# Will this change to a Trainium2 kernel pass its check?

The kernel runs 3 model parts in a row (nemotron, olmoe, olmo) on the 8 cores of one Trainium2 chip. It is written with Tile and Bass and kept as a source tree under src/, which a build step joins into one file. The check builds it, runs it in the instruction-level simulator with the race detector on, and compares the outputs with a reference. The source before the change passes.

## The change

~~~diff
--- a/src/olmo/plan.py
+++ b/src/olmo/plan.py
@@ -22,8 +22,8 @@
     "const": Span(R4, 9216, "e.expand", "o.finish"),
     "small": Span(R6, 5984, "e.expand", "o.finish"),
 }
-SHORT = ("xt", "v", "t", "kt", "et", "mixt", "mt", "hidt", "warm")
-LONG = ("qk", "ss", "col", "rot", "s", "mix", "den", "gain", "y", "x1", "gu", "z", "sum")
+SHORT = ("xt", "qk", "ss", "col", "rot", "v", "t", "kt", "et", "mixt", "mt", "hidt", "warm")
+LONG = ("s", "mix", "den", "gain", "y", "x1", "gu", "z", "sum")
 BANKS = {
     "short": (0, 1, 2), **dict.fromkeys(SHORT, "short"),
     "long": (3, 4, 5, 6, 7), **dict.fromkeys(LONG, "long"),
--- a/src/olmo/scores.py
+++ b/src/olmo/scores.py
@@ -6,14 +6,14 @@
     L.kt_slots = [area.slots(NT, [128, NJ, 128], BF16, "kt") for area in (L.sb.kt_even, L.sb.kt_odd)]
     L.kt = [keys_transpose(L, g) for g in range(NT)]
 def all_scores(L):
-    open_scores(L)
+    for g in range(NT, NG):
+        if g == 2 * NT - 1:
+            finish_qk(L)
+        L.kt.append(keys_transpose(L, g))
+        if g % NT == NT - 1:
+            scores(L, g // NT - 1)
+    scores(L, NR - 1)
     project_v(L)
-    for rnd in range(1, NR):
-        L.kt += [keys_transpose(L, g) for g in range(NT * rnd, NT * (rnd + 1))]
-        if rnd == 1:
-            finish_qk(L)
-        scores(L, rnd - 1)
-    scores(L, NR - 1)
 def keys_transpose(L, g):
     kt = next(L.kt_slots[g // NT % 2])
     in_banks(L, "kt", kt[:], 4 if g == NG - 1 else 8, transposed(L, L.w["k_past"][g]), BF16)
--- a/src/olmo/values.py
+++ b/src/olmo/values.py
@@ -3,15 +3,18 @@
 from src.common.norms import times
 from src.common.pe import accumulate, by_dve, in_banks, transposed
 from src.common.softmax import exp_rows
-from src.olmo.config import B, GP, HD, HL, NG, NJ1, PAIRS, SCALE
+from src.olmo.config import B, GP, HD, HL, NG, NJ, NJ1, PAIRS, SCALE
 def mix(L, meanwhile):
     softmax(L)
     transpose_weights(L)
+    L.ps_mix = L.ps("mix", [128, PAIRS])
     for g in range(NG):
-        weighted_values(L, g)
+        weighted_values(L, g, L.w["v_past"][g], range(NJ), start=True, stop=False)
         if g == 3:
             denominators(L)
             meanwhile()
+    for g in range(NG):
+        weighted_values(L, g, [L.v_new[:, g, :]], [NJ], start=False, stop=True)
     mix_to_rows(L)
 def softmax(L):
     nc, tile = L.nc, L.sb.weights.tile
@@ -42,12 +45,10 @@
     nc.tensor.matmul(ps[:], L.c.ones_f[:], diag[:], start=True, stop=True)
     L.rden = tile([128, PAIRS], F32, "rden")
     nc.vector.tensor_copy(L.rden[:], ps[:])
-def weighted_values(L, g):
-    if g == 0:
-        L.ps_mix = L.ps("mix", [128, PAIRS])
+def weighted_values(L, g, values, slots, **flags):
     cols = slice(g * GP, (g + 1) * GP)
-    values = [*L.w["v_past"][g], L.v_new[:, g, :]]
-    accumulate(L.nc, L.ps_mix[:, cols], ((v, L.et[:, j, cols]) for j, v in enumerate(values)))
+    pairs = ((v, L.et[:, j, cols]) for v, j in zip(values, slots))
+    accumulate(L.nc, L.ps_mix[:, cols], pairs, skip_group_check=True, **flags)
 def mix_to_rows(L):
     nc, tile = L.nc, L.sb.weights.tile
     mt = tile([128, HL, B], BF16, "mixt")
--- a/src/schedule.py
+++ b/src/schedule.py
@@ -16,7 +16,7 @@
 from src.olmo.mlp import mlp
 from src.olmo.plan import BANKS as O_BANKS
 from src.olmo.project import project as o_project
-from src.olmo.scores import all_scores, first_keys
+from src.olmo.scores import all_scores, first_keys, open_scores
 from src.olmo.values import mix
 from src.olmoe import attend as e_attend
 from src.olmoe import finish as e_finish
@@ -85,13 +85,14 @@
         o_loads.load_cache(o, e.y_moves)
         e_finish.finish(e, o.x_halves)
         enter("o.start")
+        o_prepare.build_rotation(o)
         first_keys(o)
+        open_scores(o)
         o_qkv.take_x(o)
         o_qkv.project_qk(o)
         e_finish.collect(e)
 def olmo(enter, e, o, p):
     with o.xchg.block("olmo", o_qkv.make_room(o), o_finish.TRANSFERS):
-        o_prepare.build_rotation(o)
         o_qkv.rotate_qk(o)
         enter("o.attend")
         all_scores(o)
~~~

## Review

The diff reorders all_scores, moves open_scores and build_rotation earlier, moves qk, ss, col and rot to the short banks, and splits each accumulation of weighted_values in two. From the hunk in src/olmo/scores.py: which tiles do open_scores, keys_transpose and scores take, and where does finish_qk fall?

~~~text
$ cat -n src/olmo/scores.py | sed -n '1,60p'
1	from src.common.base import BF16
2	from src.common.pe import in_banks, transposed
3	from src.olmo.config import NG, NJ, NR, NT
4	from src.olmo.qkv import finish_qk, project_v
5	def first_keys(L):
6	    L.kt_slots = [area.slots(NT, [128, NJ, 128], BF16, "kt") for area in (L.sb.kt_even, L.sb.kt_odd)]
7	    L.kt = [keys_transpose(L, g) for g in range(NT)]
8	def all_scores(L):
9	    open_scores(L)
10	    project_v(L)
11	    for rnd in range(1, NR):
12	        L.kt += [keys_transpose(L, g) for g in range(NT * rnd, NT * (rnd + 1))]
13	        if rnd == 1:
14	            finish_qk(L)
15	        scores(L, rnd - 1)
16	    scores(L, NR - 1)
17	def keys_transpose(L, g):
18	    kt = next(L.kt_slots[g // NT % 2])
19	    in_banks(L, "kt", kt[:], 4 if g == NG - 1 else 8, transposed(L, L.w["k_past"][g]), BF16)
20	    return kt
21	def open_scores(L):
22	    L.ps_s = [L.ps("s", [128, 512 if k < 4 else 128]) for k in range(5)]
23	    a = L.mask_a[:].rearrange("p s i -> p (s i)")
24	    for k, ps in enumerate(L.ps_s):
25	        b = L.mask_b[:, :4] if k < 4 else L.mask_b[:, 4:]
26	        for t in range(NT):
27	            L.nc.tensor.matmul(ps[32 * t : 32 * t + 32, :], a, b, start=True, stop=False)
28	def scores(L, rnd):
29	    last = rnd == NR - 1
30	    for k, ps in enumerate(L.ps_s):
31	        for t in range(NT):
32	            g = NT * rnd + t
33	            cols = L.kt[g][:, 4 * k : 4 * k + 4, :] if k < 4 else L.kt_new[:, g]
34	            L.nc.tensor.matmul(ps[32 * t : 32 * t + 32, :], L.qm[:, rnd, t, :], cols, start=False, stop=last)
~~~

The lines show open_scores taking five tiles "s" and writing them from mask_a and mask_b, and finish_qk falling between key transposes. The long group in the diff has five banks, so the five "s" tiles may fill it. From the calls open_scores, finish_qk and project_qk: which tiles and engines do src/olmo/qkv.py's functions use while those are held?

~~~text
$ cat -n src/olmo/qkv.py | sed -n '1,80p'
1	from src.common.base import ACT, ALU, BF16, F32, N_CORES
2	from src.common.constants import clear
3	from src.common.norms import inverse_sqrt, share_sums, totals_along
4	from src.common.pe import accumulate, in_banks
5	from src.olmo.config import B, D, DC, GP, HD, HL, NG, NL, NR, NT, ROW, ROWS2, SG
6	def make_early_room(L):
7	    L.x_halves = L.sb.x_halves.tile([B, 2 * D], BF16, "x_halves")
8	    L.ss_all = L.sb.sums.tile([N_CORES, 2 * B], F32, "ss_all")
9	    return L.x_halves, L.ss_all
10	def make_room(L):
11	    tile, late = L.sb.shared.tile, L.sb.shared_late.tile
12	    L.a_all = tile([B, N_CORES, NL], BF16, "a_all")
13	    L.b_all = tile([B, N_CORES, ROW], F32, "b_all")
14	    L.z_all = late([B, N_CORES, NL], BF16, "z_all")
15	    L.d_all = late([ROWS2, 4, ROW], F32, "d_all")
16	    clear(L.nc, L.d_all)
17	    L.v_dram = L.nc.dram_tensor("v_new_rows", [B, NL], BF16)
18	    return L.a_all, L.b_all, L.z_all, L.d_all
19	def take_x(L):
20	    nc, x = L.nc, L.x_halves
21	    L.xt = L.sb.work.tile([128, DC, B], BF16, "xt")
22	    def both_halves(ps, c):
23	        accumulate(nc, ps, ((x[:, D * t + c : D * (t + 1) : DC], L.c.ident[:B, :B]) for t in range(2)))
24	    in_banks(L, "xt", L.xt[:], DC // 2, both_halves)
25	    L.xn = L.sb.x.tile([B, D], BF16, "xn")
26	    nc.vector.tensor_tensor(L.xn[:], x[:, 0:D], x[:, D : 2 * D], ALU.add)
27	def project_qk(L):
28	    nc, work = L.nc, L.sb.work.tile
29	    L.ps_qk = L.ps("qk", [128, 2 * HL, B])
30	    for t, name in enumerate(("w_q", "w_k")):
31	        for h in range(HL):
32	            pairs = ((w[:, h * HD : (h + 1) * HD], L.xt[:, c, :]) for c, w in enumerate(L.w[name]))
33	            accumulate(nc, L.ps_qk[:, HL * t + h, :], pairs)
34	    sq = work([128, 2 * HL, B], BF16, "sq")
35	    nc.scalar.activation(sq[:], L.ps_qk[:], ACT.Square)
36	    ps_ss = L.ps("ss", [1, 2, B])
37	    accumulate(nc, ps_ss[:], ((L.c.ones[:, 0:1], sq[:, h :: HL, :]) for h in range(HL)))
38	    L.ss_mine = share_sums(L, L.ss_all, ps_ss[:].rearrange("o t b -> o (t b)"), L.sb.work, nc.vector.tensor_copy)
39	def rotate_qk(L):
40	    nc, work = L.nc, L.sb.work.tile
41	    qkg = work([128, 2 * HL, B], F32, "qkg")
42	    nc.vector.tensor_tensor(qkg[:], L.ps_qk[:], L.gqk.unsqueeze(2).to_broadcast([128, 2 * HL, B]), ALU.mult)
43	    ps = L.ps("rot", [128, 2 * HL, B])
44	    nc.tensor.matmul(ps[:], L.rot[:], qkg[:], start=True, stop=True)
45	    L.qk_rot = work([128, 2 * HL, B], F32, "qk_rot")
46	    nc.scalar.copy(L.qk_rot[:], ps[:])
47	def project_v(L):
48	    nc = L.nc
49	    ps_v = L.ps("v", [B, NL])
50	    accumulate(nc, ps_v[:], ((L.xt[:, c, :], w) for c, w in enumerate(L.w["w_v"])))
51	    vn = L.sb.work.tile([B, NL], BF16, "vn")
52	    nc.scalar.copy(vn[:], ps_v[:])
53	    nc.gpsimd.dma_start(out=L.v_dram[:, :], in_=vn[:])
54	    src = L.v_dram.rearrange("b n -> (b n)").rearrange("(g i e) -> i g e", g=NG, i=GP)
55	    nc.gpsimd.dma_start(out=L.v_new[0:128:SG, :, :], in_=src)
56	def finish_qk(L):
57	    nc, work = L.nc, L.sb.work.tile
58	    ps_t = L.ps("t", [128, 2, B])
59	    totals_along(L, ps_t[:].rearrange("p t b -> p (t b)"), L.ss_all[:])
60	    r = work([128, 2, B], F32, "r_qk")
61	    inverse_sqrt(nc, r[:], ps_t[:], L.eps, 1.0 / D)
62	    factor = lambda t: r[:, t, :].unsqueeze(2).to_broadcast([128, B, HL])
63	    heads = lambda t: L.qk_rot[:, HL * t : HL * (t + 1), :].rearrange("p h b -> p b h")
64	    qt = work([128, B, HL], BF16, "qt")
65	    nc.vector.tensor_tensor(qt[:], heads(0), factor(0), ALU.mult)
66	    q = qt[:].rearrange("p b h -> p (b h)").rearrange("p (s t i) -> p s t i", s=NR, t=NT)
67	    for s in range(NR):
68	        nc.vector.tensor_copy(L.qm[:, s, :, GP * s : GP * (s + 1)], q[:, s])
69	    new = L.kt_new[:].rearrange("p g i s -> p (g i) s")[:, :, 0].rearrange("p (b h) -> p b h", h=HL)
70	    nc.vector.tensor_tensor(new, heads(1), factor(1), ALU.mult)
~~~

The diff moves open_scores and build_rotation in src/schedule.py ahead of take_x, project_qk and e_finish.collect. Which blocks and calls stand before and after the moved lines?

~~~text
$ cat -n src/schedule.py | sed -n '28,107p'
28	from src.olmoe.overflow import TRANSFERS as OVERFLOW_TRANSFERS
29	from src.olmoe.overflow import hidden_overflow
30	from src.olmoe.overflow import make_room as make_overflow_room
31	from src.olmoe.plan import BANKS as E_BANKS
32	from src.olmoe.rows import rows, share
33	def run(p):
34	    n = Layer(p, "nemotron", p.outs[0], N_BANKS, warm_cols=128)
35	    e = Layer(p, "olmoe", p.outs[1], E_BANKS)
36	    o = Layer(p, "olmo", p.outs[2], O_BANKS)
37	    nemotron(p.arena.enter, n, e)
38	    olmoe(p.arena.enter, n, e, o)
39	    olmo(p.arena.enter, e, o, p)
40	def nemotron(enter, n, e):
41	    enter("n.start")
42	    n_start(n)
43	    enter("n.attend")
44	    n_attend(n)
45	    enter("n.project")
46	    sent = n_project(n)
47	    enter("n.up")
48	    n.own.fetch()
49	    n_loads.load_third(n, [sent])
50	    n.c.fill_rest()
51	    e_prepare.load_small_inputs(e)
52	    e_prepare.make_constants(e)
53	    n_expand(n)
54	    enter("n.down")
55	    e_loads.load_ahead(e)
56	    n_loads.load_fourth(n)
57	    e_prepare.finish_constants(e)
58	    e.x = e.sb.x.tile([NEXT_T, NEXT_D], BF16, "e_x")
59	    with n.xchg.block("sum", (*n_down.make_room(n), e.x), n_down.TRANSFERS + n_finish.TRANSFERS):
60	        n_down.contract(n)
61	        enter("n.finish")
62	        n_finish.finish(n, e.x, lambda: (e_loads.load_behind(e, n.xchg.sent(e.x)), e_prepare.spread_input_gain(e)))
63	def olmoe(enter, n, e, o):
64	    enter("e.attend")
65	    with e.xchg.block("rows", e_attend.make_room(e), e_attend.TRANSFERS):
66	        e_attend.attend(e)
67	        n_finish.store(n, e.x)
68	        enter("e.rows")
69	        rows(e)
70	        enter("e.share")
71	        share(e)
72	    enter("e.gather")
73	    room = (*make_overflow_room(e), *e_finish.make_room(e), *o_qkv.make_early_room(o))
74	    with e.xchg.block("hidden", room, OVERFLOW_TRANSFERS + e_finish.TRANSFERS + 1):
75	        e_gather(e)
76	        hidden_overflow(e)
77	        enter("e.expand")
78	        e_expand(e)
79	        o_prepare.load_small_inputs(o)
80	        o_prepare.make_constants(o)
81	        enter("e.down")
82	        o_loads.load_first(o)
83	        e_down(e)
84	        enter("e.finish")
85	        o_loads.load_cache(o, e.y_moves)
86	        e_finish.finish(e, o.x_halves)
87	        enter("o.start")
88	        first_keys(o)
89	        o_qkv.take_x(o)
90	        o_qkv.project_qk(o)
91	        e_finish.collect(e)
92	def olmo(enter, e, o, p):
93	    with o.xchg.block("olmo", o_qkv.make_room(o), o_finish.TRANSFERS):
94	        o_prepare.build_rotation(o)
95	        o_qkv.rotate_qk(o)
96	        enter("o.attend")
97	        all_scores(o)
98	        enter("o.values")
99	        o_loads.load_out_gate_up(o)
100	        mix(o, lambda: e_finish.store(e, o.xn[:]))
101	        enter("o.project")
102	        o_project(o)
103	        enter("o.mlp")
104	        mlp(o)
105	        enter("o.finish")
106	        o_finish.finish(o)
107	        p.settle(read=(o.row_b,), written=(o.ss_mine, o.a_mine, o.b_mine, o.z_mine, o.d_mine, o.v_new))
~~~

The schedule shows o.start holding first_keys, take_x, project_qk and collect, and o_prepare.make_constants, not yet read, called earlier in e.expand (lines 77-80); whether it makes the masks is open. The diff passes skip_group_check, start and stop into accumulate of src/common/pe.py. How does that function turn them into per-matmul flags, and how does it find its last pair?

~~~text
$ cat -n src/common/pe.py | sed -n '1,60p'
1	from src.common.base import ACT, ALU, F32, bcast_mid
2	def accumulate(nc, out, pairs, start=True, stop=True, each=None, **how):
3	    pairs = list(pairs)
4	    for i, (lhsT, rhs) in enumerate(pairs):
5	        last = nc.tensor.matmul(
6	            out, lhsT=lhsT, rhs=rhs, start=start and i == 0, stop=stop and i == len(pairs) - 1, **how
7	        )
8	        if each:
9	            each(last)
10	    return last
11	def side_by_side(nc, out, width, pairs, start=True, stop=True):
12	    for i, (lhsT, rhs) in enumerate(pairs):
13	        nc.tensor.matmul(
14	            out[:, i * width : (i + 1) * width], lhsT=lhsT, rhs=rhs, start=start and i == 0, stop=stop,
15	            skip_group_check=True,
16	        )
17	def copy_by(nc, k):
18	    return nc.scalar.copy if k % 2 else nc.vector.tensor_copy
19	def in_banks(L, name, out, size, fill, dtype=F32, move=None):
20	    n = out.shape[1]
21	    for k, at in enumerate(range(0, n, size)):
22	        part = out[:, at : min(at + size, n)]
23	        ps = L.ps(name, list(part.shape), dtype)
24	        for i in range(part.shape[1]):
25	            fill(ps[:, i], at + i)
26	        if move:
27	            last = move(k, part, ps[:])
28	        else:
29	            last = copy_by(L.nc, k)(out=part, in_=ps[:])
30	        first = last if at == 0 else first
31	    return first
32	def transposed(L, blocks, ident=None):
33	    ident = L.c.ident[:] if ident is None else ident
34	    return lambda ps, i: L.nc.tensor.transpose(ps, blocks[i], ident)
35	def move_scaled(nc, k, out, ps, gain):
36	    if k % 2 == 0:
37	        return nc.vector.tensor_tensor(out=out, in0=ps, in1=bcast_mid(gain, out.shape[2]), op=ALU.mult)
38	    for j in range(out.shape[1]):
39	        last = nc.scalar.activation(out=out[:, j], in_=ps[:, j], func=ACT.Copy, scale=gain[:, j : j + 1])
40	    return last
41	def times_gain(L, gain, size):
42	    return lambda k, out, ps: move_scaled(L.nc, 0, out, ps, gain[:, size * k : size * (k + 1)])
43	def by_dve(L):
44	    return lambda _, out, ps: L.nc.vector.tensor_copy(out, ps)
45	def row_to_all(nc, ps, row, ones):
46	    nc.tensor.matmul(ps, lhsT=ones, rhs=row, start=True, stop=True)
47	def spread_rows(nc, ps, rows, spread):
48	    accumulate(nc, ps, ((spread[:, j], rows[:, j]) for j in range(8)))
49	def keep_warm(L, n, bank="warm", behind=None):
50	    if not n:
51	        return
52	    nc, zeros, cols = L.nc, L.c.zeros, L.warm_cols
53	    ps = L.ps(bank)
54	    if behind is not None:
55	        k = behind.shape[0]
56	        nc.tensor.matmul(ps[:, :8], lhsT=zeros[:k, :128], rhs=behind, start=True, stop=True)
57	    for _ in range(n):
58	        nc.tensor.matmul(ps[:, 0:cols], lhsT=zeros[:, 0:128], rhs=zeros[:, 0:cols], start=True, stop=True)
~~~

The schedule also shows enter("o.values") and load_out_gate_up right after all_scores, which project_v now ends. The diff edits the bank lists SHORT and LONG in src/olmo/plan.py and leaves its spans alone. Which areas hold w_v, xt and kt, which bytes follow them in later phases, and which banks do the tile names get?

~~~text
$ cat -n src/olmo/plan.py | sed -n '1,60p'
1	from src.common.arena import LOW, MID, R2, R3, R4, R5, R6, SIDE, Span
2	from src.common.base import KIB
3	AREAS = {
4	    "w_qkv": Span(MID, 24 * KIB, "e.down", "o.attend"),
5	    "keys_first": Span(MID + 24 * KIB, 16 * KIB, "e.down", "o.attend"),
6	    "keys": Span(MID + 40 * KIB, 32 * KIB, "e.finish", "o.attend"),
7	    "values": Span(LOW, 48 * KIB, "e.finish", "o.values"),
8	    "w_o": Span(MID, 8 * KIB, "o.values", "o.project"),
9	    "gate_up": Span(MID + 8 * KIB, 64 * KIB, "o.values", "o.mlp"),
10	    "w_down": Span(LOW, 32 * KIB, "o.project", "o.mlp"),
11	    "sums": Span(R2 + 10272, 384, "e.gather", "o.attend"),
12	    "shared": Span(R3, 9216, "o.start", "o.finish"),
13	    "shared_late": Span(R2, 6176, "o.start", "o.finish"),
14	    "x_halves": Span(SIDE + 24 * KIB, 8 * KIB, "e.gather", "o.start"),
15	    "x": Span(R2 + 6176, 4096, "o.start", "o.mlp"),
16	    "work": Span(R5, 5632, "o.start", "o.values"),
17	    "kt_even": Span(LOW + 48 * KIB, 16 * KIB, "o.start", "o.attend"),
18	    "kt_odd": Span(SIDE + 16 * KIB, 16 * KIB, "o.attend", "o.attend"),
19	    "weights": Span(LOW + 48 * KIB, 16 * KIB, "o.values", "o.values"),
20	    "mlp": Span(SIDE + 8 * KIB, 24 * KIB, "o.project", "o.finish"),
21	    "rows": Span(LOW + 32 * KIB, 10 * KIB, "o.mlp", "o.finish"),
22	    "const": Span(R4, 9216, "e.expand", "o.finish"),
23	    "small": Span(R6, 5984, "e.expand", "o.finish"),
24	}
25	SHORT = ("xt", "v", "t", "kt", "et", "mixt", "mt", "hidt", "warm")
26	LONG = ("qk", "ss", "col", "rot", "s", "mix", "den", "gain", "y", "x1", "gu", "z", "sum")
27	BANKS = {
28	    "short": (0, 1, 2), **dict.fromkeys(SHORT, "short"),
29	    "long": (3, 4, 5, 6, 7), **dict.fromkeys(LONG, "long"),
30	}
~~~

The names NT, NG, NJ, NJ1, GP and PAIRS occur throughout the hunks of scores.py and values.py, and the diff adds NJ to an import from src/olmo/config.py. What values do they have, and where else do v_new, v_past, et, mask_a, mask_b, qm, rot and build_rotation occur?

~~~text
$ grep -rnE '^(N[GJRT]|NJ1|GP|PAIRS|SG|B|HL|NL)\b.*=|L\.(v_new|et|mask_a|mask_b|qm|rot|kt_new)\b|v_past|def build_rotation|"w_v"' src/olmo
src/olmo/config.py:2:B = 48
src/olmo/config.py:5:HL = 2
src/olmo/config.py:8:NL = HL * HD
src/olmo/config.py:11:PAIRS = B * HL
src/olmo/config.py:12:GP = 8
src/olmo/config.py:13:NG = PAIRS // GP
src/olmo/config.py:14:SG = 128 // GP
src/olmo/config.py:15:NJ = S // SG
src/olmo/config.py:16:NJ1 = NJ + 1
src/olmo/config.py:19:NT = 4
src/olmo/config.py:20:NR = NG // NT
src/olmo/config.py:29:        "w_v": cols,
src/olmo/config.py:33:        "v_past": (None, EVERY, None, None),
src/olmo/values.py:30:    L.et = L.sb.weights.tile([128, NJ1, PAIRS], BF16, "et")
src/olmo/values.py:33:    in_banks(L, "et", L.et[:], (NJ1 + 1) // 2, transpose, BF16, by_dve(L))
src/olmo/values.py:49:    values = [*L.w["v_past"][g], L.v_new[:, g, :]]
src/olmo/values.py:50:    accumulate(L.nc, L.ps_mix[:, cols], ((v, L.et[:, j, cols]) for j, v in enumerate(values)))
src/olmo/scores.py:23:    a = L.mask_a[:].rearrange("p s i -> p (s i)")
src/olmo/scores.py:25:        b = L.mask_b[:, :4] if k < 4 else L.mask_b[:, 4:]
src/olmo/scores.py:33:            cols = L.kt[g][:, 4 * k : 4 * k + 4, :] if k < 4 else L.kt_new[:, g]
src/olmo/scores.py:34:            L.nc.tensor.matmul(ps[32 * t : 32 * t + 32, :], L.qm[:, rnd, t, :], cols, start=False, stop=last)
src/olmo/prepare.py:23:    L.kt_new = tile([128, NG, GP, SG], BF16, "kt_new")
src/olmo/prepare.py:24:    L.qm = tile([128, NR, NT, 32], BF16, "qm")
src/olmo/prepare.py:25:    L.v_new = tile([128, NG, HD], BF16, "v_new")
src/olmo/prepare.py:26:    clear(nc, L.kt_new, L.qm, L.v_new)
src/olmo/prepare.py:27:    a = L.mask_a = tile([128, NT, GP], BF16, "mask_a")
src/olmo/prepare.py:31:    b = L.mask_b = tile([128, 5, GP, SG], BF16, "mask_b")
src/olmo/prepare.py:40:def build_rotation(L):
src/olmo/prepare.py:49:    L.rot = tile([128, 128], F32, "o_rot")
src/olmo/prepare.py:50:    nc.vector.tensor_scalar(L.rot[:], ident[:], cols[:, 0:1], None, ALU.mult)
src/olmo/prepare.py:52:        to, hi = L.rot[:, lo : lo + 64], slice(64 - lo, 128 - lo)
src/olmo/loads.py:5:    for name in ("w_q", "w_k", "w_v"):
src/olmo/loads.py:20:    L.stream.load("o_values", cache_loads(L, L.sb.values, "v_past", range(NG)))
src/olmo/qkv.py:44:    nc.tensor.matmul(ps[:], L.rot[:], qkg[:], start=True, stop=True)
src/olmo/qkv.py:50:    accumulate(nc, ps_v[:], ((L.xt[:, c, :], w) for c, w in enumerate(L.w["w_v"])))
src/olmo/qkv.py:55:    nc.gpsimd.dma_start(out=L.v_new[0:128:SG, :, :], in_=src)
src/olmo/qkv.py:68:        nc.vector.tensor_copy(L.qm[:, s, :, GP * s : GP * (s + 1)], q[:, s])
src/olmo/qkv.py:69:    new = L.kt_new[:].rearrange("p g i s -> p (g i) s")[:, :, 0].rearrange("p (b h) -> p b h", h=HL)
~~~

pe.py lines 2 to 10 set start on the first pair of each accumulate; lines 11 to 16 set it once for a whole tile. After the change mix has eight-column groups, 12 from 96 over 8 as config.py gives PAIRS as 48 times 2, and a restart falls between a group's two passes for every group but the last. What does a start flag do to the other columns of its bank?

~~~text
$ grep -rnE 'pending.?zero|zero.?region|skip_group_check|start_tensor_calc|has_written|accumulat.*(flag|bank|region)|start=True' docs
(library or docs, not printed)
~~~

schedule.py line 91 calls e_finish.collect while five "s" tiles are now open, and plan.py gives "s" five banks, 3 to 7. build_rotation may take "col", which the diff moves to the short banks. Which PSUM tiles does e_finish take?

~~~text
$ grep -rnE 'L\.ps\(|e\.ps\(|in_banks\(L|keep_warm\(|^def |"(short|long)": \(|^(SHORT|LONG|BANKS)|dict\.fromkeys|self\.ps\b|def ps' src/olmoe/finish.py
5:def make_room(L):
12:def finish(L, x_next):
14:def collect(L):
17:def store(L, x_next):
~~~

The search over docs pointed to the PSUM page, 02-psum.md, lines 105 to 173, and to start clearing the written bits of the whole bank for the quadrants written, which the simulator models too. finish.py's matching lines show no PSUM tile by those names. From src/schedule.py line 91: do collect and store take banks that the open "s" tiles hold?

~~~text
$ cat -n src/olmoe/finish.py | sed -n '1,30p'
1	from src.common.base import ALU, BF16
2	from src.common.routes import store_on_rank0
3	from src.olmoe.config import DT, F, NEXT_T, T, TEAM
4	TRANSFERS = 2 + TEAM
5	def make_room(L):
6	    L.hid_all = L.sb.hid_all.tile([128, TEAM, F], BF16, "hid_all")
7	    L.full = [[L.sb.full.tile([T, DT], BF16, f"full{t}{m}") for m in range(TEAM)] for t in range(2)]
8	    halves = [t for team in L.full for t in team]
9	    for t in halves:
10	        L.nc.gpsimd.memset(t[:], 0.0)
11	    return L.hid_all, *halves
12	def finish(L, x_next):
13	    L.xchg.hand_on(x_next, slice(0, NEXT_T), L.y[0:NEXT_T, :].unsqueeze(1))
14	def collect(L):
15	    groups = [(m, m + TEAM) if m else (TEAM,) for m in range(TEAM)]
16	    L.xchg.collect_by_ports(lambda r: L.full[r // TEAM][r % TEAM], L.y, groups, first=NEXT_T)
17	def store(L, x_next):
18	    moves = [(L.out[0:NEXT_T, :], x_next)]
19	    for m in range(TEAM):
20	        mine = L.full[0][m] if m else L.y
21	        res = L.sb.out.tile([T, DT], BF16, f"res{m}")
22	        L.nc.vector.tensor_tensor(out=res[:], in0=mine[:], in1=L.full[1][m][:], op=ALU.add)
23	        moves.append((L.out[NEXT_T:, DT * m : DT * (m + 1)], res[NEXT_T:]))
24	    store_on_rank0(L.tc, moves)
~~~

The PSUM page settles the meaning of start but leaves the other moves of the diff open. The schedule hunk puts build_rotation, at src/olmo/prepare.py line 40, first in o.start, ahead of the block that makes a_all, b_all, z_all and d_all. Which areas, tiles and engines does it use, and are mask_a and mask_b finished in make_constants?

~~~text
$ cat -n src/olmo/prepare.py | sed -n '1,60p'
1	from src.common.base import ALU, BF16, F32
2	from src.common.constants import clear, select
3	from src.common.pe import row_to_all
4	from src.common.stream import Load
5	from src.olmo.config import B, EPS, GP, HD, HL, NEG, NG, NL, NR, NT, SG
6	def load_small_inputs(L):
7	    ins = L.ins
8	    L.row_b = L.sb.small.tile([1, 6, 128], BF16, "row_b")
9	    L.row_g = L.sb.small.tile([1, 2, NL], BF16, "row_g")
10	    loads = []
11	    for k, name in enumerate(("cos", "sin")):
12	        loads += [Load(L.row_b, ins[name][:, :], L.row_b[:, k, 64 * h : 64 * h + 64]) for h in range(2)]
13	    for k, name in ((2, "g_qn"), (4, "g_kn")):
14	        gains = ins[name][:].rearrange("(o h e) -> o h e", o=1, h=HL)
15	        loads.append(Load(L.row_b, gains, L.row_b[:, k : k + 2, :]))
16	    for k, name in enumerate(("g_a2", "g_m2")):
17	        loads.append(Load(L.row_g, ins[name][:].unsqueeze(0), L.row_g[:, k, :]))
18	    L.stream.small("o", loads)
19	def make_constants(L):
20	    nc, tile = L.nc, L.sb.const.tile
21	    L.eps = tile([128, 1], F32, "o_eps")
22	    nc.gpsimd.memset(L.eps[:], EPS)
23	    L.kt_new = tile([128, NG, GP, SG], BF16, "kt_new")
24	    L.qm = tile([128, NR, NT, 32], BF16, "qm")
25	    L.v_new = tile([128, NG, HD], BF16, "v_new")
26	    clear(nc, L.kt_new, L.qm, L.v_new)
27	    a = L.mask_a = tile([128, NT, GP], BF16, "mask_a")
28	    nc.gpsimd.memset(a[:], NEG)
29	    select(nc, a[:], a[:], [[0, NT], [-1, GP]], ALU.not_equal, 1)
30	    select(nc, a[:], a[:], [[0, NT], [0, GP]], ALU.is_ge, -1, base=GP)
31	    b = L.mask_b = tile([128, 5, GP, SG], BF16, "mask_b")
32	    nc.gpsimd.memset(b[:], 1.0)
33	    select(nc, b[:], b[:], [[0, 5], [-1, GP], [0, SG]], ALU.is_equal, 1)
34	    select(nc, b[:, 4], b[:, 4], [[0, GP], [-1, SG]], ALU.is_ge, -SG, base=SG * GP, fill=1.0)
35	    L.perm_f = tile([128, NR, NT, GP], F32, "perm_f")
36	    L.perm = L.sb.small.tile([128, NR, NT, GP], BF16, "perm")
37	    by_row = L.c.ident_f[:].rearrange("p (t s i) -> p s t i", t=NT, s=4)[:, :NR]
38	    for t in (L.perm_f, L.perm):
39	        nc.gpsimd.tensor_copy(t[:], by_row)
40	def build_rotation(L):
41	    nc, tile, ident = L.nc, L.sb.const.tile, L.c.ident_f
42	    nc.vector.tensor_scalar(L.row_b[:, 1, 64:128], L.row_b[:, 1, 64:128], -1.0, None, ALU.mult)
43	    ps = L.ps("col", [128, 6])
44	    for k in range(6):
45	        nc.tensor.matmul(ps[:, k : k + 1], L.row_b[:, k, :], L.c.ones[0:1, 0:1], start=True, stop=True)
46	    cols = tile([128, 6], F32, "cols")
47	    nc.vector.tensor_copy(cols[:], ps[:])
48	    L.gqk = cols[:, 2:6]
49	    L.rot = tile([128, 128], F32, "o_rot")
50	    nc.vector.tensor_scalar(L.rot[:], ident[:], cols[:, 0:1], None, ALU.mult)
51	    for lo in (0, 64):
52	        to, hi = L.rot[:, lo : lo + 64], slice(64 - lo, 128 - lo)
53	        nc.vector.scalar_tensor_tensor(to, ident[:, hi], cols[:, 1:2], to, ALU.mult, ALU.add)
54	def build_gains(L):
55	    ps = L.ps("gain", [B, 2, NL])
56	    row_to_all(L.nc, ps[:].rearrange("b k n -> b (k n)"), L.row_g[:].rearrange("o k n -> o (k n)"), L.c.ones[0:1, :B])
57	    L.gains = L.sb.small.tile([B, 2, NL], BF16, "gains")
58	    L.nc.vector.tensor_copy(L.gains[:], ps[:])
~~~

The PSUM page says a restart clears bits but not data. The diff reshapes mix in src/olmo/values.py around line 6. Does any line there save the first-pass sums before the second pass, how many groups run, and which readers use ps_mix?

~~~text
$ cat -n src/olmo/values.py | sed -n '1,70p'
1	from src.common.base import ALU, AXIS, BF16, F32
2	from src.common.exchange import SLOTS
3	from src.common.norms import times
4	from src.common.pe import accumulate, by_dve, in_banks, transposed
5	from src.common.softmax import exp_rows
6	from src.olmo.config import B, GP, HD, HL, NG, NJ1, PAIRS, SCALE
7	def mix(L, meanwhile):
8	    softmax(L)
9	    transpose_weights(L)
10	    for g in range(NG):
11	        weighted_values(L, g)
12	        if g == 3:
13	            denominators(L)
14	            meanwhile()
15	    mix_to_rows(L)
16	def softmax(L):
17	    nc, tile = L.nc, L.sb.weights.tile
18	    mx = tile([128, 5], F32, "mx")
19	    for k, ps in enumerate(L.ps_s):
20	        nc.vector.tensor_reduce(mx[:, k : k + 1], ps[:], AXIS.X, ALU.max)
21	    m, nb = tile([128, 1], F32, "m"), tile([128, 1], F32, "nb")
22	    nc.vector.tensor_reduce(m[:], mx[:], AXIS.X, ALU.max)
23	    times(nc, nb[:], m[:], -SCALE)
24	    L.e = tile([128, NJ1 * 128], BF16, "e")
25	    L.sums = tile([128, 5], F32, "sums")
26	    for k, ps in enumerate(L.ps_s):
27	        e = L.e[:, 512 * k : 512 * k + (512 if k < 4 else 128)]
28	        exp_rows(nc, e, ps[:], nb[:], L.sums[:, k : k + 1], scale=SCALE)
29	def transpose_weights(L):
30	    L.et = L.sb.weights.tile([128, NJ1, PAIRS], BF16, "et")
31	    blocks = [L.e[:, 128 * j : 128 * (j + 1)] for j in range(NJ1)]
32	    transpose = transposed(L, blocks, L.perm[:].rearrange("p s t i -> p (s t i)"))
33	    in_banks(L, "et", L.et[:], (NJ1 + 1) // 2, transpose, BF16, by_dve(L))
34	def denominators(L):
35	    nc, tile = L.nc, L.sb.weights.tile
36	    den = tile([128, 1], F32, "den")
37	    nc.vector.tensor_reduce(den[:], L.sums[:], AXIS.X, ALU.add)
38	    nc.vector.reciprocal(den[:], den[:])
39	    diag = tile([128, PAIRS], F32, "diag_den")
40	    times(nc, diag[:], L.perm_f[:].rearrange("p s t i -> p (s t i)"), den[:])
41	    ps = L.ps("den", [128, PAIRS])
42	    nc.tensor.matmul(ps[:], L.c.ones_f[:], diag[:], start=True, stop=True)
43	    L.rden = tile([128, PAIRS], F32, "rden")
44	    nc.vector.tensor_copy(L.rden[:], ps[:])
45	def weighted_values(L, g):
46	    if g == 0:
47	        L.ps_mix = L.ps("mix", [128, PAIRS])
48	    cols = slice(g * GP, (g + 1) * GP)
49	    values = [*L.w["v_past"][g], L.v_new[:, g, :]]
50	    accumulate(L.nc, L.ps_mix[:, cols], ((v, L.et[:, j, cols]) for j, v in enumerate(values)))
51	def mix_to_rows(L):
52	    nc, tile = L.nc, L.sb.weights.tile
53	    mt = tile([128, HL, B], BF16, "mixt")
54	    nc.vector.tensor_tensor(
55	        mt[:], L.ps_mix[:].rearrange("p (b h) -> p h b", h=HL), L.rden[:].rearrange("p (b h) -> p h b", h=HL), ALU.mult
56	    )
57	    L.a_mine = tile([B, HL * HD], BF16, "a_mine")
58	    rows = L.a_mine[:].rearrange("b (h e) -> b h e", h=HL)
59	    in_banks(L, "mixt", rows, HL, transposed(L, [mt[:, h, :] for h in range(HL)]), BF16, by_dve(L))
60	    L.xchg.gather(L.a_all[:], L.a_mine[:], SLOTS)
~~~

Earlier lines left open how a PSUM tile of one name gets a bank and when the bank is handed on, which decides whether moving qk, ss, col and rot to banks 0 to 2 or opening "s" early can block. From L.ps in pe.py and scores.py: which lines across src/ define the pools and slots?

~~~text
$ grep -rnE 'def ps\b|self\.ps\b|\.banks\b|banks\[|space="PSUM"|PSUM|def slots|psum' src
src/nemotron/down.py:20:        return banks[c % 4][:, c // 4 * 256 : c // 4 * 256 + T]
src/nemotron/up.py:28:    where = [(banks[f % 5], (f // 5) * 256) for f in range(FF_T)]
src/common/layer.py:38:        self.ps = Banks(program.arena, banks)
src/common/arena.py:40:    def slots(self, n, shape, dtype, name):
src/common/arena.py:59:        return self.arena.psum.tile(shape, dtype, name=f"ps_{name}", offset=BANK_BYTES * bank)
src/common/arena.py:61:    def __init__(self, sbuf, psum, plans):
src/common/arena.py:62:        self.sbuf, self.psum, self.plans, self.now = sbuf, psum, plans, STAGES[0]
src/common/arena.py:75:    with tc.tile_pool(name="sbuf", bufs=1) as sbuf, tc.psum_pool(name="psum", bufs=1) as psum:
src/common/arena.py:76:        yield Arena(sbuf, psum, plans)
src/olmoe/routing.py:31:def slots_on_partitions(L):
~~~

values.py shows mix_to_rows line 55 reading ps_mix straight after the groups, and no saving copy of the first-pass sums. The pool grep pointed to src/common/layer.py line 38 and src/common/arena.py line 59, where a bank number becomes a fixed PSUM offset; it did not show how a bank is handed on, so that stays open. The question for this check: do the written bits cleared by later starts decide the outcome?

## Verdict

1. The change splits each group of mix into a pass over v_past with start=True and stop=False, and, after the loop over g, a v_new pass with start=False. 2. Before, values.py lines 45-50 finished a group, v_new included, before the next start. 3. The groups are 8-column slices of one [128, 96] tile, ps_mix (config.py lines 2, 5, 11-13: 48*2 = 96, 96/8 = 12 groups). pe.py line 6 passes start on the first pair of each call. 4. The PSUM page says a start clears the written bits of the whole bank for the quadrants written. The output spans 128 partitions, so each later group's start clears the bits of the earlier ones. Groups 0 to 10 then meet cleared bits, and their v_new matmul overwrites the past sum; group 11 alone adds. skip_group_check silences the error, and mix_to_rows line 55 reads the result: wrong values. 5. Key order holds: round 0 scores follow finish_qk, and a kt slot is reused after its scores. project_v reads w_qkv and work inside their spans (plan.py lines 4, 16) and stands before the o.values loads and mix. 6. prepare.py makes row_b (line 8) and the masks (lines 27-34) earlier; qk is last read at qkv.py line 42, before rot is taken. 7. Open: bank hand-over in src/common/arena.py and the inside of collect_by_ports, where a deadlock could come first. finish.py lines 14-16 themselves take no PSUM tile, so a block is unlikely. Step 4 weighs most.

Forecast: wrong values.

## The check

~~~text
tile_stack_nemotron_olmoe_olmo.py: 49 modules, 2601 lines
Relative error of output 0 in the simulator: 6.282e-03
Relative error of output 1 in the simulator: 7.243e-03
Relative error of output 2 in the simulator: 5.634e-01
E   AssertionError: relative error 5.633703e-01 > 2e-2 in output 2
E   assert 0.5633702963222512 < 0.02
1 failed
~~~

## Finding the cause

The check names output 2 alone as out of tolerance, with relative error 5.634e-01; no lock or race was reported. This reads src/olmo/values.py as changed, following the split passes of the diff. Which lines now set start and stop for the groups, and where would a single start for the whole tile go?

~~~text
$ cat -n src/olmo/values.py | sed -n '1,62p'
1	from src.common.base import ALU, AXIS, BF16, F32
2	from src.common.exchange import SLOTS
3	from src.common.norms import times
4	from src.common.pe import accumulate, by_dve, in_banks, transposed
5	from src.common.softmax import exp_rows
6	from src.olmo.config import B, GP, HD, HL, NG, NJ, NJ1, PAIRS, SCALE
7	def mix(L, meanwhile):
8	    softmax(L)
9	    transpose_weights(L)
10	    L.ps_mix = L.ps("mix", [128, PAIRS])
11	    for g in range(NG):
12	        weighted_values(L, g, L.w["v_past"][g], range(NJ), start=True, stop=False)
13	        if g == 3:
14	            denominators(L)
15	            meanwhile()
16	    for g in range(NG):
17	        weighted_values(L, g, [L.v_new[:, g, :]], [NJ], start=False, stop=True)
18	    mix_to_rows(L)
19	def softmax(L):
20	    nc, tile = L.nc, L.sb.weights.tile
21	    mx = tile([128, 5], F32, "mx")
22	    for k, ps in enumerate(L.ps_s):
23	        nc.vector.tensor_reduce(mx[:, k : k + 1], ps[:], AXIS.X, ALU.max)
24	    m, nb = tile([128, 1], F32, "m"), tile([128, 1], F32, "nb")
25	    nc.vector.tensor_reduce(m[:], mx[:], AXIS.X, ALU.max)
26	    times(nc, nb[:], m[:], -SCALE)
27	    L.e = tile([128, NJ1 * 128], BF16, "e")
28	    L.sums = tile([128, 5], F32, "sums")
29	    for k, ps in enumerate(L.ps_s):
30	        e = L.e[:, 512 * k : 512 * k + (512 if k < 4 else 128)]
31	        exp_rows(nc, e, ps[:], nb[:], L.sums[:, k : k + 1], scale=SCALE)
32	def transpose_weights(L):
33	    L.et = L.sb.weights.tile([128, NJ1, PAIRS], BF16, "et")
34	    blocks = [L.e[:, 128 * j : 128 * (j + 1)] for j in range(NJ1)]
35	    transpose = transposed(L, blocks, L.perm[:].rearrange("p s t i -> p (s t i)"))
36	    in_banks(L, "et", L.et[:], (NJ1 + 1) // 2, transpose, BF16, by_dve(L))
37	def denominators(L):
38	    nc, tile = L.nc, L.sb.weights.tile
39	    den = tile([128, 1], F32, "den")
40	    nc.vector.tensor_reduce(den[:], L.sums[:], AXIS.X, ALU.add)
41	    nc.vector.reciprocal(den[:], den[:])
42	    diag = tile([128, PAIRS], F32, "diag_den")
43	    times(nc, diag[:], L.perm_f[:].rearrange("p s t i -> p (s t i)"), den[:])
44	    ps = L.ps("den", [128, PAIRS])
45	    nc.tensor.matmul(ps[:], L.c.ones_f[:], diag[:], start=True, stop=True)
46	    L.rden = tile([128, PAIRS], F32, "rden")
47	    nc.vector.tensor_copy(L.rden[:], ps[:])
48	def weighted_values(L, g, values, slots, **flags):
49	    cols = slice(g * GP, (g + 1) * GP)
50	    pairs = ((v, L.et[:, j, cols]) for v, j in zip(values, slots))
51	    accumulate(L.nc, L.ps_mix[:, cols], pairs, skip_group_check=True, **flags)
52	def mix_to_rows(L):
53	    nc, tile = L.nc, L.sb.weights.tile
54	    mt = tile([128, HL, B], BF16, "mixt")
55	    nc.vector.tensor_tensor(
56	        mt[:], L.ps_mix[:].rearrange("p (b h) -> p h b", h=HL), L.rden[:].rearrange("p (b h) -> p h b", h=HL), ALU.mult
57	    )
58	    L.a_mine = tile([B, HL * HD], BF16, "a_mine")
59	    rows = L.a_mine[:].rearrange("b (h e) -> b h e", h=HL)
60	    in_banks(L, "mixt", rows, HL, transposed(L, [mt[:, h, :] for h in range(HL)]), BF16, by_dve(L))
61	    L.xchg.gather(L.a_all[:], L.a_mine[:], SLOTS)
~~~

The relative error of output 2 fits lost partial sums, though the printed output does not name the tile. The earlier grep pointed to the PSUM page, 02-psum.md, lines 154 to 173. Does a start on the first matmul in a bank serve groups in disjoint columns?

~~~text
$ cat -n docs/trainium-docs/memories/02-psum.md | sed -n '150,176p'
(library or docs, not printed)
~~~

pe.py lines 11 to 16 set one start for a tile with several column groups, so the order of the PE instructions matters to such a scheme. Does the library's tile.py say that one engine's instructions keep their program order, or may the scheduler move a matmul on other columns ahead of the first?

~~~text
$ grep -rnE 'program order|in order per engine|reorder|per-engine order|priorit' lib/concourse/tile.py
(library or docs, not printed)
~~~

The page, lines 156 to 158, gives two idioms, both with the group check skipped, for groups open at once in one bank and quadrant: one start, on the matmul issued first there, with the groups in disjoint columns, or a zero fill with start=False throughout. tile.py mentions priorities and late issue, so the issue order of disjoint columns needs settling. Do the libraries order a start=False matmul after the bank's start=True one?

~~~text
$ grep -rnE 'zero_region|zero region|skip_group_check|accumulate_flags|matmul.*(order|bank)|bank.*(order|depend)|same engine.*order|in-order|out of order|reorder' lib/concourse
(library or docs, not printed)
~~~

The order of instructions may be described in docs/SKILL.md; the earlier search over docs was for start flags, not for instruction order. Does that page describe the order of instructions on one engine, or of disjoint slices of one tile?

~~~text
$ grep -rnE '[Rr]eorder|program order|out.of.order|overlapping region|has_written|disjoint' docs/SKILL.md
(nothing)
~~~

pe.py lines 11 to 16 use one start for a tile of disjoint columns. Which callers across src/ use side_by_side or skip_group_check, and which of them set a single start for a tile of several groups?

~~~text
$ grep -rnE 'side_by_side\(|skip_group_check|start=(c|k|g|i|j|f|m|t|first)|start=False|add_dep|high_priority|ordered|memset\(ps' src
src/nemotron/norm1.py:10:    side_by_side(L.nc, ps, n, ((row[:, c, :], L.c.ident[0:n, 0:n]) for c in range(XC)))
src/nemotron/norm1.py:27:    side_by_side(nc, row, TH, ((c16[:, a : a + 1], ident[0:TH, 0:TH]) for a in range(2)))
src/nemotron/norm1.py:36:        side_by_side(nc, ps, TH, ((view[j // XC][:, a, j % XC, :], L.idc[:, a, :]) for j, a in tiles))
src/nemotron/norm1.py:82:    side_by_side(L.nc, rep, TH, ((L.cols[:, a, :], L.c.ident[:, 0:TH]) for a in range(2)))
src/nemotron/norm1.py:86:    side_by_side(L.nc, L.rstd_ps, TH, ((L.c.ones[:], L.diag[:, a, :]) for a in range(2)))
src/nemotron/norm1.py:112:            rhs=L.c.ident[0 : 2 * TQ, 0 : 2 * TQ], start=s == 0, stop=True, skip_group_check=True,
src/nemotron/down.py:24:            start=i == 0 and c < 4, stop=i == FF_T - 1, skip_group_check=True,
src/nemotron/norm2.py:26:        accumulate(L.nc, out, pairs, start=a == 0, each=each, skip_group_check=True)
src/nemotron/project.py:20:        side_by_side(nc, ps, TH, ((one, L.c.ident[:, 0:TH]) for one in own), stop=False)
src/nemotron/project.py:25:        accumulate(nc, L.x2_ps[n][:, 0:T], pairs, start=False, stop=h == HEADS - 1, each=each, skip_group_check=True)
src/nemotron/project.py:39:                skip_group_check=True,
src/nemotron/up.py:35:            start=(n, r) == order[0] and f < 5, stop=(n, r) == order[-1], skip_group_check=True,
src/nemotron/up.py:55:        nc.tensor.matmul(out, lhsT=gr[:], rhs=L.rows2[:, f, :], start=False, stop=True, skip_group_check=True)
src/nemotron/finish.py:11:    accumulate(nc, red, pairs, each=L.xchg.reader(recv), skip_group_check=True)
src/nemotron/attend.py:49:            self.s[:, 0:3:2], lhsT=L.c.ident[:], rhs=L.mask[:], start=True, stop=False, skip_group_check=True
src/nemotron/attend.py:61:                    start=False, stop=i == 1, skip_group_check=True,
src/nemotron/attend.py:78:        side_by_side(nc, pt, TH, ((block, L.c.ident[:, 0:TH]) for block in blocks))
src/nemotron/attend.py:85:            start=True, stop=False, skip_group_check=True,
src/nemotron/attend.py:87:        nc.tensor.matmul(o[:, TH:T], lhsT=L.v[:, 1, :], rhs=pts[:, 2, :], start=False, stop=True, skip_group_check=True)
src/nemotron/qkv.py:5:def project(L, out, w, j, part="all", start=False):
src/nemotron/qkv.py:8:        out[:, lo:hi], lhsT=w, rhs=L.u[:, j, lo:hi], start=start, stop=j == KT - 1, skip_group_check=True
src/nemotron/qkv.py:14:        project(L, L.kk, L.w["w_k"][j], j, start=j == 0)
src/nemotron/qkv.py:19:        project(L, L.zv, L.w["w_v"][j], j, part=part, start=j == 0)
src/nemotron/qkv.py:27:            project(L, L.z[h], w(h, j), j, start=j == 0)
src/nemotron/qkv.py:48:    accumulate(L.nc, z, [(gr[:], L.rows[:, k, :])], start=False, skip_group_check=True)
src/nemotron/qkv.py:59:                start=i + m == 0, stop=m == 1, skip_group_check=True,
src/common/pe.py:11:def side_by_side(nc, out, width, pairs, start=True, stop=True):
src/common/pe.py:15:            skip_group_check=True,
src/olmoe/down.py:58:def add_to(L, ps_y, lhsT, rhs, start=False, stop=False):
src/olmoe/overflow.py:41:            accumulate(nc, ps[name][:], pairs, start=c == 0, stop=c == 1)
src/olmo/values.py:17:        weighted_values(L, g, [L.v_new[:, g, :]], [NJ], start=False, stop=True)
src/olmo/values.py:51:    accumulate(L.nc, L.ps_mix[:, cols], pairs, skip_group_check=True, **flags)
src/olmo/mlp.py:35:            L.nc.tensor.matmul(ps, L.x1t[:, c, :], L.w[name][c][:, cols], start=c == 0, stop=c == DC - 1)
src/olmo/project.py:32:            nc.tensor.matmul(ps[n], mt[:, c, :], w[:, 128 * n : 128 * (n + 1)], start=c == 0, stop=c == DC - 1)
src/olmo/project.py:44:            start=c % 8 == 0, stop=False, skip_group_check=True,
src/olmo/project.py:59:            accumulate(nc, ps[:, k, :], [(z_rows[:, c:D:DC], diag[:])], start=False, skip_group_check=True)
src/olmo/scores.py:34:            L.nc.tensor.matmul(ps[32 * t : 32 * t + 32, :], L.qm[:, rnd, t, :], cols, start=False, stop=last)
~~~

The pe.py listing and the tree grep show single starts for a tile of several groups: src/common/pe.py lines 14-15, src/nemotron/norm2.py line 26 and src/nemotron/down.py line 24. The SKILL.md search found nothing, and the library lines did not settle how the scheduler orders disjoint columns, so that stays open. Does one start, on the first group only, restore output 2?

The check names output 2: relative error 5.634e-01 against a bound of 2e-2; outputs 0 and 1 pass. In src/olmo/values.py, line 12 gives start=True to every group's v_past pass, line 17 start=False to its v_new pass. The 12 groups are 8-column slices of one ps_mix tile with 128 partitions. By the PSUM page a start clears the written bits of the whole bank on the quadrants written. After the starts of later groups, the v_new matmul of an earlier group finds its bits clear and overwrites the past sum. The last group started keeps its sum. Line 51 skips the group check, so no error was raised. The line that set it off is the start=True in the split loop of mix.

~~~diff
--- a/src/olmo/values.py
+++ b/src/olmo/values.py
@@ -9,7 +9,7 @@
     transpose_weights(L)
     L.ps_mix = L.ps("mix", [128, PAIRS])
     for g in range(NG):
-        weighted_values(L, g, L.w["v_past"][g], range(NJ), start=True, stop=False)
+        weighted_values(L, g, L.w["v_past"][g], range(NJ), start=g == 0, stop=False)
         if g == 3:
             denominators(L)
             meanwhile()
~~~

The check likely passes: group 0 alone clears the bank, the first matmul of each later group overwrites its own columns with clear bits, and the v_new pass adds. Output 2 likely returns below 2e-2. The remaining doubt is whether the scheduler keeps group 0's first matmul ahead of the other columns.

~~~text
tile_stack_nemotron_olmoe_olmo.py: 49 modules, 2601 lines
Relative error of output 0 in the simulator: 6.282e-03
Relative error of output 1 in the simulator: 7.243e-03
Relative error of output 2 in the simulator: 8.837e-03
1 passed
~~~

## Why

In src/olmo/values.py the change split each group of mix into a v_past pass with start=True and, after the loop over all groups, a v_new pass with start=False. The groups are 8-column slices of one tile, ps_mix. According to memories/02-psum.md, start=True on trn2 clears the written bits of the whole 2 KiB bank for each quadrant it writes; a later start=False matmul accumulates on set bits and overwrites on clear ones. So, in source order, the v_new matmul of every group but the last replaced its v_past sum. Output 2 had relative error 5.634e-01; changing only the v_past flag to start=g == 0 brought it to 8.837e-03. In source order, ps_mix held where no start=True matmul into it fell between a group's first and last matmul, and failed where later groups' starts fell there.

Read before the verdict: src/olmo/scores.py:1-60, src/olmo/qkv.py:1-80, src/schedule.py:28-107, src/common/pe.py:1-60, src/olmo/plan.py:1-60, src/olmoe/finish.py:1-30, src/olmo/prepare.py:1-60, src/olmo/values.py:1-70.
